# Will this change to a Trainium2 kernel pass its check?

The kernel runs 3 model parts in a row (llama1b, internvit, internlm) on the 8 cores of one Trainium2 chip. It is written with Tile and Bass and kept as a source tree under src/, which a build step joins into one file. The check builds it, runs it in the instruction-level simulator with the race detector on, and compares the outputs with a reference. The source before the change passes.

## The change

~~~diff
--- /dev/null
+++ b/src/common/ping.py
@@ -0,0 +1,21 @@
+from concourse.replica_groups import get_cc_xor_peer_info
+from src.common.lanes import Gate
+def ping(e, order):
+    e.ping_n = getattr(e, "ping_n", 0) + 1
+    e.pings = {r: Gate(e.tc, f"ping{e.ping_n}_{r}", []) for r in range(1, 8)}
+    if not hasattr(e, "ping_said"):
+        e.ping_said = Gate(e.tc, "pingsaid", [])
+    for r in e.pings:
+        e.pings[r].raise_by(1)
+    g = e.nc.gpsimd
+    for arm in g.switch_core_id(n=512):
+        rank = arm.logical % 8
+        to = get_cc_xor_peer_info(arm.logical, rank, node_id_4=arm.node_id_4)
+        if rank:
+            g.remote_sem_update(e.pings[rank].sem, e.ping_said.sem, pid=to.peer_pid, routing_id=to.peer_routing_id, dma_engine_mask=to.peer_dma_mask & -to.peer_dma_mask)
+            g.wait_ge(e.ping_said.sem, 1)
+    for arm in e.nc.sync.switch_core_id(n=512):
+        if arm.logical % 8 == 0:
+            for r in order:
+                e.nc.sync.wait_ge(e.pings[r].sem, e.pings[r].count)
+
--- a/src/steps.py
+++ b/src/steps.py
@@ -1,4 +1,5 @@
 from src.common import consts, rank0, vectors, warm
+from src.common.ping import ping
 from src.internlm import down as lm_down
 from src.internlm import fold as lm_fold
 from src.internlm import front as lm_front
@@ -35,6 +36,8 @@
     e.stream.want(*held[:n])
     del held[:n]
 def after_early(e, step, pid, held):
+    if step in ():
+        ping(e, {"R0": [1, 2, 3, 4, 5, 6, 7], "R5": [7, 6, 5, 4, 3, 2, 1], "B0": [4, 5, 6, 7, 1, 2, 3], "B1": [3, 2, 1, 7, 6, 5, 4]}[step])
     if step == "k0":
         consts.picker(e)
     elif step == "F2":
@@ -88,6 +91,8 @@
     halves = {"R": f"r{2 * int(step[1:]) + 1}"}.get(step[0], step)
     if halves in SENDS:
         SENDS[halves](e)
+    if step in ("L2",):
+        ping(e, {"L2": [1, 2, 3, 4, 5, 6, 7], "L5": [7, 6, 5, 4, 3, 2, 1], "W4": [4, 5, 6, 7, 1, 2, 3], "P0": [3, 2, 1, 7, 6, 5, 4]}[step])
     if step in TABLES:
         e.nc.scalar.preload_act_table_set(TABLES[step])
     if step == "s3":
~~~

## Review

The change adds src/common/ping.py and has src/steps.py call ping at step L2. Where in src/steps.py does the call stand, and what runs before and after it?

~~~text
$ cat -n src/steps.py | sed -n '1,80p'
1	from src.common import consts, rank0, vectors, warm
2	from src.internlm import down as lm_down
3	from src.internlm import fold as lm_fold
4	from src.internlm import front as lm_front
5	from src.internlm import tail as lm_tail
6	from src.internlm import up as lm_up
7	from src.internvit import attention as iv_attention
8	from src.internvit import down as iv_down
9	from src.internvit import fold as iv_fold
10	from src.internvit import front as iv_front
11	from src.internvit import middle as iv_middle
12	from src.internvit import project as iv_project
13	from src.internvit import tail as iv_tail
14	from src.internvit import up as iv_up
15	from src.llama import attention, early, front, hidden, middle, rotary, tail
16	EARLY = {
17	    "N": early.norm, "P": early.spread, "F": front.columns, "f": front.factors, "Q": front.project, "q": front.queries, "y": front.queries_first, "z": front.queries_last, "k": front.keys_values, "R": rotary.products,
18	    "h": rotary.sums, "H": rotary.heads, "S": attention.scores, "D": attention.maxima, "J": attention.maxima_first, "K": attention.maxima_last,
19	    "M": attention.max_rows, "T": attention.weights, "t": attention.mask, "V": attention.values, "X": attention.columns, "W": attention.output,
20	    "A": middle.residual, "C": middle.factors, "E": middle.scale, "B": middle.spread, "G": lambda e, j: hidden.run(e, 0, j), "I": lambda e, j: hidden.run(e, 1, j),
21	    "g": lambda e, j: hidden.gate(e, 0, j), "u": lambda e, j: hidden.up(e, 0, j), "p": lambda e, j: hidden.multiply(e, 0, j), "w": warm.keep,
22	    "a": lambda e, j: hidden.part(e, 0, j, "gate", range(8)), "b": lambda e, j: hidden.part(e, 0, j, "gate", range(8, 16)),
23	    "c": lambda e, j: hidden.part(e, 0, j, "up", range(8)), "d": lambda e, j: hidden.part(e, 0, j, "up", range(8, 16)), "s": lm_fold.run,
24	}
25	LATE = {
26	    "L": tail.left, "a": tail.sum_left, "n": iv_front.norm, "p": iv_front.spread, "R": lambda e, i: (tail.right(e, 2 * i), tail.right(e, 2 * i + 1)), "r": tail.right, "c": tail.right_piece, "Y": tail.sum_right,
27	    "Q": iv_project.run, "v": iv_project.value_rows, "S": iv_attention.scores, "D": iv_attention.maxima, "M": iv_attention.max_rows,
28	    "T": iv_attention.weights, "V": iv_attention.values, "X": iv_attention.columns, "W": iv_attention.output,
29	    "e": iv_middle.early, "N": iv_middle.norm, "P": iv_middle.spread, "U": iv_up.run, "G": iv_down.run, "Z": iv_tail.run,
30	    "b": rank0.part, "w": warm.keep, "s": lm_fold.run, "y": lm_front.norm, "z": lm_front.spread, "K": lm_up.run, "J": lm_down.run, "O": lm_tail.run,
31	}
32	EXP, LN_EXP, GELU = "exp_and_others", "natural_log_exp_and_others", "gelu_apprx_tanh_and_others"
33	def more(e, held, n, *marks):
34	    e.sp.wait(*marks)
35	    e.stream.want(*held[:n])
36	    del held[:n]
37	def after_early(e, step, pid, held):
38	    if step == "k0":
39	        consts.picker(e)
40	    elif step == "F2":
41	        rotary.load(e, 3, 6, e.nc.sync)
42	        vectors.load_biases(e)
43	        vectors.load_gains(e, [n for n in vectors.GAINS if n != "llama1b_g_a"], e.nc.sync)
44	        more(e, held, 1, e.at["hE", "got"])
45	        middle.load(e, pid, 0)
46	        more(e, held, 2)
47	    elif step == "Q2":
48	        consts.bias_rows(e)
49	    elif step == "W0":
50	        vectors.turn_biases(e)
51	    elif step == "A0":
52	        more(e, held, 1, e.at["o2", "got"])
53	    elif step == "B0":
54	        more(e, held, 1, e.at["h0", "got"])
55	        middle.load(e, pid, 1)
56	    elif step == "B1":
57	        more(e, held, len(held), e.at["h1", "got"])
58	    elif step == "W5":
59	        attention.send(e, 3)
60	        e.pool.wait(e.stream.mark["w_up", 2])
61	        attention.send(e, 4)
62	        attention.send(e, 5)
63	        more(e, held, 4, e.at["o5", "got"])
64	        through = [lane.last() for lane in (e.pe, e.act, e.dve, e.pool)]
65	        e.stream.join(12, *through)
66	        e.stream.join(13, *through)
67	    elif step == "I0":
68	        tail.clear(e)
69	        iv_fold.load(e, 0, [e.at["columns", 1]])
70	    elif step == "I3":
71	        iv_fold.run(e, 0)
72	        iv_fold.load(e, 1, [e.at["fold", 0]])
73	    elif step == "I5":
74	        iv_fold.run(e, 1)
75	    elif step == "s1":
76	        lm_fold.release(e, 0, 0)
77	    elif step == "I7":
78	        e.at["hTB free"] = e.pe.last()
79	        e.nc.scalar.preload_act_table_set(LN_EXP)
80	SENDS = {
~~~

Where over src/ are Gate, remote_sem_update, switch_core_id and raise_by defined or used?

~~~text
$ grep -rnE 'Gate\(|class Gate|remote_sem_update|switch_core_id|raise_by|get_cc_xor_peer_info' src
src/llama/early.py:10:    for arm in g.switch_core_id(n=512):
src/llama/early.py:13:    e.at["early"] = gate.raise_by(16)
src/llama/middle.py:19:            e.at["own", half] = gate.raise_by(16)
src/llama/rotary.py:8:        done = gate.raise_by(16)
src/internvit/fold.py:11:        e.at["scale", i] = [gate.raise_by(16)]
src/internvit/fold.py:15:        e.at["scale", i].append(gate.raise_by(16))
src/internvit/fold.py:28:        e.at["bias row"] = gate.raise_by(16)
src/common/rank0.py:1:from concourse.replica_groups import get_cc_xor_peer_info
src/common/rank0.py:36:    for arm in g.switch_core_id(n=512):
src/common/rank0.py:40:        to = get_cc_xor_peer_info(arm.logical, rank, node_id_4=arm.node_id_4)
src/common/rank0.py:51:    e.at[name, "got"], e.at[name, "sent"] = got.raise_by(arrivals), sent.raise_by(16 * len(pairs))
src/common/sections.py:5:    end, done = Gate(e.tc, f"{name}_end", []), {}
src/common/sections.py:17:        done[end.raise_by(3)] = [*(t[:] for t in e.arena.touched.values()), e.banks.tensor[:], *(e.stream.tensors[s][:] for s in sorted(e.stream.touched))]
src/common/stream.py:25:                self.mark[key] = self.mark[key, i] = gate.raise_by(16)
src/common/lanes.py:25:class Gate:
src/common/lanes.py:28:    def raise_by(self, n):
src/common/vectors.py:22:        e.at[name] = gate.raise_by(16)
src/common/vectors.py:29:        e.at["bias_rows"] = gate.raise_by(16)
src/common/env.py:20:        g = Gate(self.tc, name, tensors)
src/common/exchange.py:11:        e.at[name, "got"] = got.raise_by(16)
src/common/exchange.py:12:        e.at[name, "sent"] = sent.raise_by(e.nc.gpsimd.remote_dma_broadcast_local_sem_inc)
src/common/exchange.py:20:        word = e.nc.gpsimd.remote_sem_update_broadcast(gate.sem, said.sem, replica_group_size=8, release=buffers, **how)
src/common/exchange.py:21:        e.at[name] = gate.raise_by(word.ins.remote_sem_inc())
src/common/exchange.py:22:        e.at[name, "sent"] = said.raise_by(word.ins.local_sem_inc())
~~~

src/steps.py lines 1 to 79 showed the early steps; the late function with the ping was cut off. The grep showed Gate in src/common/lanes.py and a similar per-core arm in src/common/rank0.py. What surrounds the ping call in the late function?

~~~text
$ cat -n src/steps.py | sed -n '80,150p'
80	SENDS = {
81	    "L2": lambda e: tail.send_left(e, 0), "L4": lambda e: tail.send_left(e, 1), "L5": lambda e: tail.send_left(e, 2),
82	    "b0": lambda e: tail.send_right(e, 0, 2), "r7": lambda e: tail.send_right(e, 2, 4), "r9": lambda e: tail.send_right(e, 4, 5),
83	    **{f"W{u}": lambda e, u=u: iv_attention.send(e, u, u + 1) for u in range(5)},
84	    "G0": lambda e: (iv_down.send(e, 0, 1), tail.send_right(e, 5, 7)), "G2": lambda e: iv_down.send(e, 1, 3), "G4": lambda e: iv_down.send(e, 3, 5),
85	}
86	TABLES = {"N0": GELU}
87	def after_late(e, step):
88	    halves = {"R": f"r{2 * int(step[1:]) + 1}"}.get(step[0], step)
89	    if halves in SENDS:
90	        SENDS[halves](e)
91	    if step in TABLES:
92	        e.nc.scalar.preload_act_table_set(TABLES[step])
93	    if step == "s3":
94	        lm_fold.release(e, 0, 1)
95	    elif step == "N0":
96	        e.exchange.credit("part2 free", [e.arena.h3Tb[:]], [e.at[o, "sent"] for o in ("o20", "o21", "o22", "o23", "o24")])
97	    elif step == "L2":
98	        iv_front.ones(e)
99	        iv_fold.biases(e)
100	    elif step == "p1":
101	        for q in range(2):
102	            e.stream.release(("w_down", q), e.at["down"], e.at["h21", "got"])
103	    elif step == "Q1":
104	        e.stream.release("w2_qkv", e.at["qkv2", 1])
105	    elif step == "c55":
106	        e.exchange.credit("hid free", [t[:] for t in (e.arena.h4T, e.arena.recv4a, e.arena.recv4b, e.arena.y4)], [e.at["down"]])
107	    elif step == "b2":
108	        lm_down.residual(e)
109	def run_early(e, order, pid, held):
110	    for step in order.split():
111	        EARLY[step[0]](e, int(step[1]))
112	        after_early(e, step, pid, held)
113	def run_late(e, order):
114	    for step in order.split():
115	        if step in "[]":
116	            e.kept = e.banks.keep(1 if step == "[" else 0)
117	            continue
118	        LATE[step[0]](e, int(step[1:]))
119	        after_late(e, step)
~~~

What does src/common/rank0.py do around lines 36 to 51, and who raises its semaphores?

~~~text
$ cat -n src/common/rank0.py | sed -n '1,75p'
1	from concourse.replica_groups import get_cc_xor_peer_info
2	from src.common.rows import first_row
3	ENGINES = {rank: 16 if rank < 4 else 8 for rank in range(8)}
4	ARRIVALS = sum(ENGINES.values())
5	LEFT, RIGHT = slice(0, 1024), slice(1024, 2048)
6	PARTS = (
7	    ("y0a", [(1, 3, LEFT), (3, 6, LEFT)], [("y0", half) for half in range(2)]),
8	    ("y0b", [(0, 3, RIGHT), (0, 1, LEFT)], [("y0 right", 0), ("y0 right", 1)]),
9	    ("y0c", [(3, 6, RIGHT)], [("y0 right", 2)]),
10	    ("y1a", [(1, 3, LEFT)], [("y1", 0), ("y1", 1)]),
11	    ("y1b", [(3, 6, LEFT)], [("y1", 2)]),
12	)
13	NAMES = [name for name, _, _ in PARTS] + ["y2a", "y2b"]
14	def buffers(nc, dtype):
15	    return {name: nc.dram_tensor(f"{name}_all", [sum(hi - lo for lo, hi, _ in blocks), 8, 16, 1024], dtype) for name, blocks, _ in PARTS}
16	def transfers(e, i):
17	    a = e.arena
18	    if i >= len(PARTS):
19	        side = i - len(PARTS)
20	        all_blocks = (a.y2l, a.y2r)[side]
21	        dst = lambda rank: all_blocks[0:96, 128 * rank : 128 * rank + 128]
22	        return f"y2{'ab'[side]}", all_blocks, [(dst, a.y2[0:96, side, :])], [("y2", side)]
23	    name, blocks, marks = PARTS[i]
24	    tensor, out, n, pairs = getattr(a, name[:2]), e.y[name], 0, []
25	    for lo, hi, cols in blocks:
26	        r = first_row(lo)
27	        pairs.append((lambda rank, n=n, end=n + hi - lo: out[n:end, rank, :, :], tensor[r : r + 16 * (hi - lo), cols]))
28	        n += hi - lo
29	    return name, out, pairs, marks
30	def part(e, i):
31	    g, own = e.nc.gpsimd, i < len(PARTS)
32	    name, out, pairs, marks = transfers(e, i)
33	    got, sent = e.gate("got_" + name, [out]), e.gate("sent_" + name, [])
34	    arrivals = (ARRIVALS if own else ARRIVALS - ENGINES[0]) * len(pairs)
35	    marks = [e.at[m] for m in marks if e.pool.seen.get(e.at[m][0].num, 0) < e.at[m][1]]
36	    for arm in g.switch_core_id(n=512):
37	        for mark in marks:
38	            g.wait_ge(*mark)
39	        rank = arm.logical % 8
40	        to = get_cc_xor_peer_info(arm.logical, rank, node_id_4=arm.node_id_4)
41	        assert bin(to.peer_dma_mask).count("1") == ENGINES[rank]
42	        for dst, src in pairs if rank or own else ():
43	            g.remote_dma(dst(rank), src, got.sem, sent.sem, pid=to.peer_pid, routing_id=to.peer_routing_id, dma_engine_mask=to.peer_dma_mask)
44	        if rank:
45	            g.sem_inc(got.sem, arrivals)
46	        missing = 16 - (ENGINES[rank] if rank or own else 0)
47	        if missing:
48	            g.sem_inc(sent.sem, missing * len(pairs))
49	    for sem, count in marks:
50	        e.pool.seen[sem.num] = max(count, e.pool.seen.get(sem.num, 0))
51	    e.at[name, "got"], e.at[name, "sent"] = got.raise_by(arrivals), sent.raise_by(16 * len(pairs))
52	def store(e, queue, pid, name):
53	    i, n = int(name[1]), 0
54	    rows = e.y[name][:, :, :, :].rearrange("t c r n -> (t c r) n")
55	    for lo, hi, cols in dict((p[0], p[1]) for p in PARTS)[name]:
56	        out, end = e.outs[i][128 * (lo - i) : 128 * (hi - i), cols], n + 128 * (hi - lo)
57	        queue.dma_start(out=out, in_=rows[n:end, :], cond=pid < 1, max_dma_last_dim=4096)
58	        n = end
59	def store_side(e, queue, pid, side):
60	    queue.dma_start(out=e.outs[2][:, (LEFT, RIGHT)[side]], in_=(e.arena.y2l, e.arena.y2r)[side][0:96, :], cond=pid < 1)
~~~

The grep put class Gate at line 25 of src/common/lanes.py. How does Gate allocate its semaphore, and what does raise_by count?

~~~text
$ cat -n src/common/lanes.py | sed -n '1,80p'
1	from src.common.names import AF, OP
2	class Lane:
3	    def __init__(self, tc, eng, name):
4	        self.eng, self.name, self.sem, self.count, self.seen = eng, name, tc.alloc_semaphore(name), 0, {}
5	    def mark(self, ins):
6	        ins.then_inc(self.sem, 1)
7	        self.count += 1
8	        return self.sem, self.count
9	    def last(self):
10	        return self.sem, self.count
11	    def settle(self):
12	        self.wait(self.last())
13	    def wait(self, *marks):
14	        for m in marks:
15	            if m is not None and self.seen.get(m[0].num, 0) < m[1]:
16	                self.eng.wait_ge(*m)
17	                self.seen[m[0].num] = m[1]
18	    def copy(self, out, in_, scale=None):
19	        act = self.name == "act"
20	        if scale is None:
21	            return (self.eng.copy if act else self.eng.tensor_copy)(out=out, in_=in_)
22	        if act:
23	            return self.eng.activation(out=out, in_=in_, func=AF.Copy, scale=scale)
24	        return self.eng.tensor_scalar(out=out, in0=in_, scalar1=scale, scalar2=None, op0=OP.mult)
25	class Gate:
26	    def __init__(self, tc, name, tensors):
27	        self.name, self.sem, self.count, self.tensors = name, tc.alloc_semaphore(name), 0, tensors
28	    def raise_by(self, n):
29	        self.count += n
30	        return self.sem, self.count
~~~

The earlier grep showed no other direct use of remote_sem_update in src/. Where in lib/ are remote_sem_update and the core switch defined, and where does the simulator or the race detector handle them?

~~~text
$ grep -rnE 'remote_sem_update|def switch_core_id|def get_cc_xor_peer_info|remote_sem_inc' lib/concourse
(library or docs, not printed)
~~~

The ping call stands in after_late of src/steps.py after tail.send_left(e, 0) and before iv_front.ones; Gate takes one semaphore each; the lib grep pointed to lib/concourse/bass.py line 788 and race_detector.pyi line 210. What do docs/ say of remote_sem_update, its increment and cross-core waits?

~~~text
$ grep -rnE 'remote_sem|inbound|from other cores|other cores?['"'"'’]|cross-core|cross-worker|several workers|same semaphore|switch_core' docs
(library or docs, not printed)
~~~

Which limits on remote descriptors and semaphores does lib/concourse state?

~~~text
$ grep -rnE 'def remote_sem_update|def alloc_semaphore|[Mm]ax.*semaphores|out of semaphores|def _checking_signals|def wait_ge|remote.*(ring|queue).*(full|depth|capacity)|vector.clock|unordered.*inc|SemaphoreRace|semaphore race' lib/concourse
(library or docs, not printed)
~~~

The docs grep pointed to docs/trainium-docs/programming-models/02-tile.md lines 174 and 180. src/common/env.py line 20 holds another way to make a Gate. What does src/common/sections.py do with gates and with the engines?

~~~text
$ cat -n src/common/sections.py | sed -n '1,60p'
1	from contextlib import contextmanager
2	from src.common.lanes import Gate
3	@contextmanager
4	def section(e, name, stored):
5	    end, done = Gate(e.tc, f"{name}_end", []), {}
6	    with e.tc.tile_critical(name=name, done=done):
7	        yield
8	        for g in e.gates:
9	            if g.name in stored:
10	                done[g.sem, g.count] = [t[:] for t in g.tensors]
11	            elif all(lane.seen.get(g.sem.num, 0) < g.count for lane in e.lanes):
12	                e.pool.wait((g.sem, g.count))
13	        for lane in e.lanes[:4]:
14	            lane.settle()
15	        for lane in e.lanes[:3]:
16	            lane.eng.sem_inc(end.sem, 1)
17	        done[end.raise_by(3)] = [*(t[:] for t in e.arena.touched.values()), e.banks.tensor[:], *(e.stream.tensors[s][:] for s in sorted(e.stream.touched))]
~~~

The grep in lib/ pointed to lib/concourse/bass_core_rust.pyi line 255 for remote_sem_update. By how much does it raise the remote and the local semaphore?

~~~text
$ cat -n lib/concourse/bass_core_rust.pyi | sed -n '255,332p'
(library or docs, not printed)
~~~

The section of src/common/sections.py puts into done those of e.gates whose names are in stored, and has Pool wait for each other gate whose full count no lane has yet seen; a ping Gate is made directly. The stub lines showed the signature of remote_sem_update but not its increments. How many semaphores does src/ take with gates, lanes and direct allocations, and where are L2 and e.gates set?

~~~text
$ grep -rnE 'gate\(|alloc_semaphore|gates|Lane\(|run_late\(|section\(|semaphore| L2|"L2' src
src/llama/early.py:9:    gate = e.gate("early", [a.xE])
src/llama/middle.py:11:    gate = e.gate(f"own{half}", [dst])
src/llama/hidden.py:13:def gate(e, half, j):
src/llama/hidden.py:24:    gate(e, half, j)
src/llama/rotary.py:4:    gate = e.gate(f"trig{lo}", [e.arena.trig])
src/internvit/fold.py:6:    gate, pairs = e.gate(ls, [a.flat, a.brow]), [(a.flat[:], e.ins["internvit_" + ls][:].unsqueeze(0).broadcast_to([128, 1024]))]
src/internvit/fold.py:13:        gate = e.gate("wo2", [a.wo2])
src/internvit/fold.py:24:    gate = e.gate("bias rows", [a.y0, a.brow])
src/schedule.py:30:        with section(e, "main", [f"got_{part}" for part in rank0.NAMES]):
src/schedule.py:34:            steps.run_late(e, " ".join((orders.HAND_OVER, orders.LAYER2, orders.LAYER2B, orders.LAST)))
src/common/rank0.py:33:    got, sent = e.gate("got_" + name, [out]), e.gate("sent_" + name, [])
src/common/sections.py:4:def section(e, name, stored):
src/common/sections.py:8:        for g in e.gates:
src/common/stream.py:4:        self.e, self.tensors, self.gates = e, tensors, {}
src/common/stream.py:17:            if self.n > SHARING or s not in self.gates:
src/common/stream.py:18:                self.gates[s] = e.gate(f"load{self.n:02d}", [self.tensors[s]])
src/common/stream.py:19:            gate = self.gates[s]
src/common/stream.py:23:                    gate = e.gate(f"load{self.n:02d}b", [self.tensors[s]])
src/common/lanes.py:4:        self.eng, self.name, self.sem, self.count, self.seen = eng, name, tc.alloc_semaphore(name), 0, {}
src/common/lanes.py:27:        self.name, self.sem, self.count, self.tensors = name, tc.alloc_semaphore(name), 0, tensors
src/common/vectors.py:20:        gate = e.gate(name, [e.arena.gains])
src/common/vectors.py:26:    gate = e.gate("biases", [rows])
src/common/env.py:11:        self.pe, self.act, self.dve = Lane(tc, nc.tensor, "pe"), Lane(tc, nc.scalar, "act"), Lane(tc, nc.vector, "dve")
src/common/env.py:12:        self.pool, self.sp = Lane(tc, nc.gpsimd, "pool"), Lane(tc, nc.sync, "sp")
src/common/env.py:14:        self.gates, self.at = [], {}
src/common/env.py:19:    def gate(self, name, tensors):
src/common/env.py:21:        self.gates.append(g)
src/common/exchange.py:7:        got, sent = e.gate("got_" + name, tensors[:1]), e.gate("sent_" + name, tensors[1:])
src/common/exchange.py:18:        gate, said = e.gate("credit_" + name, []), e.gate("said_" + name, [])
src/steps.py:21:    "g": lambda e, j: hidden.gate(e, 0, j), "u": lambda e, j: hidden.up(e, 0, j), "p": lambda e, j: hidden.multiply(e, 0, j), "w": warm.keep,
src/steps.py:81:    "L2": lambda e: tail.send_left(e, 0), "L4": lambda e: tail.send_left(e, 1), "L5": lambda e: tail.send_left(e, 2),
src/steps.py:97:    elif step == "L2":
src/steps.py:113:def run_late(e, order):
src/orders.py:6:HAND_OVER = "L1 s2 L2 s3 L3 s4 L4 s5 L5 a0 n0 R0 p0 r2 a1 n1 r3 r4 p1 b0"
~~~

The earlier docs grep pointed to docs/trainium-docs/programming-models/02-tile.md lines 174 and 180, the rules for critical sections. What do the rules around them demand of a semaphore that a section does not list, and of increments from other cores?

~~~text
$ cat -n docs/trainium-docs/programming-models/02-tile.md | sed -n '140,200p'
(library or docs, not printed)
~~~

src/common/lanes.py showed that Lane and Gate each allocate one semaphore; the lines read gave no total. L2 is the third step of HAND_OVER in src/orders.py line 6, behind L1 and s2. Does the changed kernel pass with one active ping?

## Verdict

1. The change adds one ping at L2, behind tail.send_left (src/steps.py line 81). The other site tests an empty tuple and never fires. No tensor is touched, no old wait is removed.
2. Semaphore race: each rank r from 1 to 7 has its own semaphore ping1_r, raised by one update through one DMA engine and awaited by Sync on rank 0 at 1. pingsaid is local to each sender and awaited once at 1, so no second ping can meet that wait. An increment of 1 per update is likely; the stub (bass_core_rust.pyi line 255) gives no number.
3. Deadlock: Sync on rank 0 blocks for seven peers. Peers reach L2 in the same traced order (run_late, lines 113 to 119), and waits use marks raised earlier in the trace, so work behind the ping on Sync is likely not needed for a peer's ping. The full exchange and stream code was not read, so this stays open but light.
4. Section end: sections.py lines 8 to 12 cover e.gates, which does not hold the new gates. They are awaited in the body instead. Their clearing or reuse was not read; likely ordered.
5. Peer: rank0.py lines 39 to 43 use the same peer call. The arms on Sync were not checked.
6. Resources: eight more semaphores. The total was not counted and is open; a refusal is the heaviest remaining risk, but less likely than a pass.

Forecast: passes.

## The check

~~~text
tile_stack_llama1b_internvit_internlm.py: 53 modules, 1651 lines
Relative error of output 0 in the simulator: 4.125e-03
Relative error of output 1 in the simulator: 5.474e-03
Relative error of output 2 in the simulator: 6.657e-03
1 passed
~~~

## What the pass rests on

The check passed with output errors of 4.125e-03, 5.474e-03 and 6.657e-03, though a pass does not show why. Does the check still accept the ping when the seven ranks raise one shared semaphore and Sync on rank 0 waits for 1 to 7 in turn?

With one semaphore for each sending rank, a wait for rank r can be met by the update of rank r alone. With one Gate under all seven keys and waits for 1, 2 and up to 7, the first wait can be met by whichever rank's update lands first. No line orders the seven updates against each other, so the race detector should raise SemaphoreRace at the intermediate waits on Sync of rank 0.

~~~diff
--- a/src/common/ping.py
+++ b/src/common/ping.py
@@ -2,7 +2,7 @@
 from src.common.lanes import Gate
 def ping(e, order):
     e.ping_n = getattr(e, "ping_n", 0) + 1
-    e.pings = {r: Gate(e.tc, f"ping{e.ping_n}_{r}", []) for r in range(1, 8)}
+    e.pings = dict.fromkeys(range(1, 8), Gate(e.tc, f"ping{e.ping_n}", []))
     if not hasattr(e, "ping_said"):
         e.ping_said = Gate(e.tc, "pingsaid", [])
     for r in e.pings:
@@ -17,5 +17,5 @@
     for arm in e.nc.sync.switch_core_id(n=512):
         if arm.logical % 8 == 0:
             for r in order:
-                e.nc.sync.wait_ge(e.pings[r].sem, e.pings[r].count)
+                e.nc.sync.wait_ge(e.pings[r].sem, r)
 
~~~

The kernel should build, and the simulator run should stop with SemaphoreRace on the shared ping semaphore, likely on worker 1, since a wait for fewer than seven increments can be met by updates of different ranks.

~~~text
tile_stack_llama1b_internvit_internlm.py: 53 modules, 1651 lines
E   concourse.bass_interp.WorkerRaceCondition: Worker process crashed during simulation: 1 (exit code 1)
E   Worker 1 raised bass_rust.SemaphoreRace: SP (I-4685) waits for semaphore $167 ping1 >= 1, which can be met by core 1 (I-3280) (incremented it to 1) and also by core 6 (I-3267) (incremented it to 7): on hardware the wait may pass after either.
1 failed
~~~

## Why

In src/common/ping.py each rank from 1 to 7 raises its own semaphore, ping1_1 to ping1_7, and Sync on rank 0 waits for each at count 1, so only that rank's update can meet the wait. This version passed. With one shared semaphore, ping1, and waits for 1 to 7 in turn, worker 1 raised SemaphoreRace: ping1 >= 1 could be met by core 1, which made it 1, and also by core 6, which made it 7. That run changed both the sharing and the awaited counts, so it does not isolate either; ping1 awaited only at 7 was not tried. Why no deadlock arose is not isolated. In these runs, one semaphore per sender awaited at its full count held, and a partial count on a semaphore shared by unordered senders failed.

Read before the verdict: src/steps.py:1-80, src/steps.py:80-150, src/common/rank0.py:1-75, src/common/lanes.py:1-80, src/common/sections.py:1-60, lib/concourse/bass_core_rust.pyi:255-332, docs/trainium-docs/programming-models/02-tile.md:140-200.
